# Will this change to a Trainium2 kernel pass its check?

The kernel runs 3 model parts in a row (gemma, jetmoe, whisper) on the 8 cores of one Trainium2 chip. It is written with Tile and Bass and kept as a source tree under src/, which a build step joins into one file. The check builds it, runs it in the instruction-level simulator with the race detector on, and compares the outputs with a reference. The source before the change passes.

## The change

~~~diff
--- a/src/common/norms.py
+++ b/src/common/norms.py
@@ -1,4 +1,5 @@
-from src.common.hw import AF, ALU, AX
+from src.common.hw import ACT, AF, ALU, AX, P
+from src.common.products import product, take
 def square_sum(nc, values, total, junk, root=None):
     how = {} if root is None else dict(scale=root)
     return nc.scalar.activation(out=junk, in_=values, func=AF.Square, accum_out=total, **how)
@@ -11,6 +12,18 @@
         accum_out=scratch[:, 0:1],
     )
     power(nc, out, scratch[:, 0:1], minus_half)
+def share_row(k, column, row, rows, exchange):
+    ps = k.psum("row", [1, P])
+    product(k.nc, ps[:], column, k.c.ident32[:])
+    written = take(k.nc, ACT, row, ps[:])
+    exchange.gather_rows(rows, row)
+    return written
+def rsqrt_of_rows(k, use, rows, eight, out, eps):
+    ps = k.psum(use, [P, 1])
+    product(k.nc, ps[:], rows[eight, :], k.c.ones32[eight, 0:1])
+    k.nc.vector.tensor_scalar_add(out[:, 0:1], ps[:], eps)
+    power(k.nc, out[:, 1:2], out[:, 0:1], k.c.minus_half[:])
+    return out[:, 1:2]
 def rsqrt_by_root(nc, out, squares, width, eps, scratch):
     nc.scalar.activation(out=scratch, in_=squares, func=AF.Sqrt, scale=1.0 / width, bias=eps)
     nc.vector.reciprocal(out, scratch)
--- a/src/gemma/body.py
+++ b/src/gemma/body.py
@@ -21,7 +21,7 @@
     transpose_x(k, t, (0, 1), DVE)
     transpose_x(k, t, (2,), ACT)
 def load_up(k):
-    load_first_group(k, "w_up", k.last_half)
+    load_first_group(k, "w_up", k.last_row)
 def load_second_group(k):
     load_gate_up(k, 1, k.last_x1T)
 STAGES = dict(
@@ -31,7 +31,7 @@
 def tokens(k, **stages):
     return {f"{name}{t}": stage(k, t) for name, stage in stages.items() for t in range(NT)}
 def prologue(k):
-    received = [*k.k_raw, *k.v, *k.mixT, *k.shares.values(), *k.h_main, *k.h_rest]
+    received = [*k.k_raw, *k.v, *k.mixT, k.rows, *k.shares, *k.h_main, *k.h_rest]
     k.ex = open_exchange(k, received, 24, 6, "a")
     load_attention(k)
     load_first_group(k, "w_gate", None)
@@ -59,15 +59,15 @@
     make_gains(k)
     steps = tokens(k, o=output_projection) | {"a3": k.a3}
     order = """
-        warm:7:4 a3 o0 load_up a3* o0* share:0:y o1 o1* share:1:y o2 o2* share:2:y warm:5:5 residual:0 input:0 share:0:x
-        o3 o3* share:3:y residual:1 input:1 share:1:x warm:4:5 residual:2 input:2 share:2:x
+        warm:7:4 a3 o0 a3* o0* o1 share:0:y load_up o1* o2 share:1:y o2* warm:5:5 residual:0 o3 share:2:y input:0
+        share:0:x o3* residual:1 share:3:y warm:6:5 input:1 share:1:x warm:4:5 residual:2
     """
     play(k, order, STAGES, steps)
 def first_units(k):
     k.hidden_tiles()
     steps = tokens(k, s=mlp_scale) | {f"u{t}": gate_up(k, 0, t, t) for t in range(NT)}
     order = """
-        u0 residual:3 input:3 share:3:x load_second u0 u0 s0 u1 s0* u0* u1 s1 u1 s1* u1* u2 u2 u2 s2
+        u0 input:2 share:2:x u0 residual:3 u0 s0 input:3 share:3:x load_second u1 s0* u0* u1 s1 u1 s1* u1* u2 u2 u2 s2
     """
     play(k, order, STAGES, steps)
     load_gate_up(k, 2, None)
--- a/src/gemma/layer.py
+++ b/src/gemma/layer.py
@@ -65,9 +65,9 @@
             setattr(self, name, tile("mid", name, [P, NT], F32))
     def mlp_tiles(self):
         tile = self.tile
-        each = [(n, t) for n in "yx" for t in range(NT)]
-        self.shares = {(n, t): tile("mid", f"shares_{n}{t}", [P, N_CORES, 1], F32) for n, t in each}
-        self.added = {(n, t): tile("mid", f"added_{n}{t}", [P, N_CORES + 1], F32) for n, t in each}
+        self.row, self.rows = tile("mid", "row", [P, P], F32), tile("mid", "rows", [P, P], F32)
+        self.shares = [tile("mid", f"shares{t}", [P, N_CORES, 1], F32) for t in range(NT)]
+        self.added = [tile("mid", f"added{t}", [P, N_CORES + 1], F32) for t in range(NT)]
         self.r = [tile("late", f"r{t}", [P, 9], F32) for t in range(NT)]
         self.x1 = tile("late", "x1", [P, NT, COLS])
         self.x1T = [(tile("mid", f"x1T{t}", [P, 2, P]), tile("mid", f"x1r{t}", [16, 2, P])) for t in range(NT)]
--- a/src/gemma/oproj.py
+++ b/src/gemma/oproj.py
@@ -1,5 +1,5 @@
 from src.common.hw import ALU, BF16, DVE, P
-from src.common.norms import rsqrt_of_parts, square_sum
+from src.common.norms import rsqrt_of_parts, rsqrt_of_rows, share_row, square_sum
 from src.common.products import accumulate, combine, scaled_sum, take_blocks, take_scaled, transpose_all
 from src.common.vectors import TokenRow, feature_blocks, one_plus, spread
 from src.gemma.config import COLS, EPS, ROOT_D
@@ -11,21 +11,26 @@
     at = 6 + "yx".index(n)
     return k.r[t][:, at : at + 1]
 def share(k, t, n):
-    k.ex.gather(k.shares[n, t][:], mine(k, t, n))
+    if n == "x":
+        k.ex.gather(k.shares[t][:], mine(k, t, n))
+        return
+    at = 32 * t
+    k.last_row = share_row(k, mine(k, t, n), k.row[at : at + 1, :], k.rows[at : at + 8, :], k.ex)
 def mean_share(k, values, total):
     square_sum(k.nc, values, total, k.junk[:, 0 : values.shape[1]], ROOT_D)
 def output_projection(k, t):
     y = k.psum("y", [P, COLS], turn=t)
     pairs = [(k.mixT[t][:, i // 2, i % 2, :], k.wo[:, i, :]) for i in range(16)]
-    k.last_half = accumulate(k.nc, y[:], pairs[:8], stop=False)
+    accumulate(k.nc, y[:], pairs[:8], stop=False)
     yield
     accumulate(k.nc, y[:], pairs[8:], start=False)
     mean_share(k, y[:], mine(k, t, "y"))
     combine(k.nc, k.yg[t][:], y[:], k.g_a2[:], ALU.mult)
 def scale(k, t, n):
-    at = "yx".index(n)
-    r = k.r[t][:, at : at + 1]
-    rsqrt_of_parts(k.nc, r, k.shares[n, t][:, :, 0], EPS, k.added[n, t][:], k.c.minus_half[:])
+    if n == "y":
+        return rsqrt_of_rows(k, "sum_y", k.rows, slice(32 * t, 32 * t + 8), k.r[t][:, 0:2], EPS)
+    r = k.r[t][:, 2:3]
+    rsqrt_of_parts(k.nc, r, k.shares[t][:, :, 0], EPS, k.added[t][:], k.c.minus_half[:])
     return r
 def residual(k, t):
     r = scale(k, t, "y")
--- a/src/gemma/plan.py
+++ b/src/gemma/plan.py
@@ -25,7 +25,7 @@
 )
 BANKS = dict(
     xT=(0, 1, 6), rot=7, k=2, v=3, q=(4, 5), scores=6, pT=1, mix=7,
-    gain_a=7, y=(2, 3), x1T=0, r2=6,
+    gain_a=7, row=1, y=(2, 3), sum_y=0, x1T=0, r2=6,
     gate=(4, 2), up=(5, 3),
     gate_pipe=(0, 2, 4), up_pipe=(1, 3, 5),
     y2=(0, 1, 2, 3, 4, 5), sum_y2=7,
~~~

## Review

The change moves the y shares from a column gather to a row gather through PSUM banks row=1 and sum_y=0. This look asks where gather_rows, open_exchange and the names that the change touches stand in src/.

~~~text
$ grep -rnE 'gather_rows|open_exchange|def gather|rsqrt_of_parts|last_half|last_row|ident32|ones32' src
src/jetmoe/dispatch.py:26:def gathered(k):
src/jetmoe/dispatch.py:30:def gather_tile(k, b):
src/jetmoe/body.py:1:from src.common.exchange import open_exchange
src/jetmoe/body.py:25:def gathered_blocks(k, first, end):
src/jetmoe/body.py:48:    k.ex = open_exchange(k, remote, SENDS, 7, "a", patient=False)
src/jetmoe/body.py:121:    k.ex_root = open_exchange(k, k.finished, len(BATCHES), 0, "c")
src/whisper/cross_attn.py:70:def gather_cmix(k):
src/whisper/body.py:1:from src.common.exchange import open_exchange
src/whisper/body.py:50:    k.ex = open_exchange(k, received, SENDS, 1, "b", patient=False)
src/whisper/mlp.py:62:    transpose_all(k.nc, k.c.ident32[:80, :80], [(pt[:, m, :], k.x2f[:, m, :]) for m in range(2)])
src/whisper/mlp.py:100:def gather_output(k, seen):
src/whisper/columns.py:47:    scaled_sum(nc, junk[:], gr[:, 0:T], 1.0 / D, k.c.ident32[:T, :T], op=ALU.mult, accum_out=st[:, 1:2])
src/whisper/columns.py:55:def gather_x(k, half, dst):
src/whisper/self_attn.py:87:def gather_mixO(k):
src/whisper/self_attn.py:89:def gather_mixC(k):
src/gemma/body.py:1:from src.common.exchange import open_exchange
src/gemma/body.py:24:    load_first_group(k, "w_up", k.last_half)
src/gemma/body.py:35:    k.ex = open_exchange(k, received, 24, 6, "a")
src/gemma/body.py:89:    k.ex_out = open_exchange(k, [k.x1_own, *k.got, *k.next], 2 * NT + 1, 4, "c")
src/gemma/layer.py:96:            out=token[:], in_=self.c.ident32[:].rearrange("p (c i) -> p i c", i=OWN), axis=AX, op=ALU.add
src/gemma/qkv.py:13:    k.nc.scalar.activation(out=k.junk[:, 0:1], in_=k.c.ones32[:, 0:1], func=AF.Exp)
src/gemma/oproj.py:2:from src.common.norms import rsqrt_of_parts, square_sum
src/gemma/oproj.py:20:    k.last_half = accumulate(k.nc, y[:], pairs[:8], stop=False)
src/gemma/oproj.py:28:    rsqrt_of_parts(k.nc, r, k.shares[n, t][:, :, 0], EPS, k.added[n, t][:], k.c.minus_half[:])
src/gemma/oproj.py:45:    k.ex.gather_rows(k.h_rest[t][:], b[:])
src/common/constants.py:13:        self.nc.vector.memset(self._tile("ones32", [P, P], F32), 1.0)
src/common/constants.py:23:        self.nc.vector.tensor_copy(self._tile("ident32", [P, P], F32), self.ident[:])
src/common/vectors.py:34:        self.ident, self.ones = (k.c.ident32, k.c.ones32) if exact else (k.c.ident, k.c.ones)
src/common/exchange.py:5:def open_exchange(k, outs, sends, lanes, stream, patient=True):
src/common/exchange.py:45:    def gather(self, dst, src):
src/common/exchange.py:47:    def gather_rows(self, dst, src):
src/common/exchange.py:104:def gather_over_cores(tc, part, whole):
src/common/exchange.py:108:    exchange.gather_rows(x[:, cols], rows)
src/common/norms.py:7:def rsqrt_of_parts(nc, out, parts, eps, scratch, minus_half):
~~~

The grep put gather_rows at src/common/exchange.py line 47, open_exchange at line 5, and share_row stands only in the change. This read asks how gather_rows sends and how the number of sends is counted.

~~~text
$ cat -n src/common/exchange.py | sed -n '1,80p'
1	from concourse.kernels.custom_comms import collective
2	from src.common.hw import ALL, ALU, N_CORES, POOL
3	from src.common.topology import arms, increments_to_root
4	RING = 34
5	def open_exchange(k, outs, sends, lanes, stream, patient=True):
6	    program = k.program
7	    n = sends + lanes if program.exchanges else RING
8	    assert sends + lanes <= RING
9	    program.exchanges += 1
10	    block = k.tc.collective(replica_groups=ALL, shared_outs=[o[:] for o in outs], sems=n, stream=stream)
11	    return Exchange(k.tc, block, n - sends - lanes, sends, patient)
12	class Exchange:
13	    def __init__(self, tc, block, spare, sends, patient):
14	        self.tc, self.block, self.patient = tc, block, patient
15	        self.cc = block.__enter__()
16	        slots = list(self.cc.sems)[spare:]
17	        self.arrivals, self.lanes = slots[:sends], slots[sends:]
18	        self.unread = []
19	    def _begin(self, tracked):
20	        lane = None
21	        if tracked:
22	            lane = self.lanes.pop(0)
23	            self.lanes.append(lane)
24	            while self.patient and any(u[0] is lane for u in self.unread):
25	                self._settle_oldest()
26	        return self.arrivals.pop(0), lane
27	    def _sent(self, lane=None, count=0, srcs=()):
28	        if lane is not None:
29	            self.unread.append((lane, count, list(srcs)))
30	        if self.block is not None:
31	            self.block.__exit__(None, None, None)
32	            self.block = None
33	    def meet(self, *outs):
34	        self.cc.wait_entry_barrier(synchronizes=[o[:] for o in outs])
35	        self._sent()
36	    def everyone(self, dst, src, repeat=None, tracked=True, later=False, **pattern):
37	        arrived, lane = self._begin(tracked)
38	        if repeat is not None:
39	            pattern["repeat"] = repeat
40	        inc = self.cc.remote_dma_broadcast_einops(dst, src, remote_sem=arrived, local_sem=lane, **pattern)
41	        self._sent(lane, self.tc.nc.gpsimd.remote_dma_broadcast_local_sem_inc, [src])
42	        if later:
43	            return arrived, inc, dst
44	        self.arrive((arrived, inc, dst))
45	    def gather(self, dst, src):
46	        self.everyone(dst, src, _pattern("R p -> S p R", src))
47	    def gather_rows(self, dst, src):
48	        self.everyone(dst, src, _pattern("R p -> S (R p)", src))
49	    def scatter(self, dst, src, **how):
50	        return self.everyone(dst, src, rearrange=_pattern("R (S i) -> S i R", src), **how)
51	    def scatter_rows(self, dst, src, **how):
52	        sizes = dict(i=src.shape[0] // N_CORES)
53	        return self.everyone(dst, src, rearrange=_pattern("R (S i) -> S (R i)", src), sizes=sizes, **how)
54	    def scatter_blocks(self, dst, src, **how):
55	        i, blocks = src.shape[0] // N_CORES, src.rearrange("p (c f) -> p c f", c=N_CORES)
56	        return self.everyone(dst, blocks, rearrange="R (S i) c f -> S (c i) R f", sizes=dict(i=i), **how)
57	    def arrive(self, arrival):
58	        slot, inc, dst = arrival
59	        self.cc.wait_inc(slot, inc, acquire=[dst])
60	    def pair(self, moves):
61	        arrived, lane = self._begin(True)
62	        share = 16 // len(moves(0))
63	        for core in arms(self.tc, [POOL]):
64	            self.cc.remote_dma_fused(
65	                [
66	                    core.transfer(core.rank ^ flip, range(n * share, (n + 1) * share), pieces, arrived)
67	                    for n, (flip, pieces) in enumerate(moves(core.rank % 2))
68	                ],
69	                local_sem=lane,
70	            )
71	        every = [piece for parity in range(2) for _, pieces in moves(parity) for piece in pieces]
72	        self._sent(lane, 16, [src for _, src in every])
73	        self.cc.wait_inc(arrived, 16, acquire=[dst for dst, _ in every])
74	    def to_root(self, parts):
75	        arrivals = [self._begin(False)[0] for _ in parts]
76	        for core in arms(self.tc, [POOL]):
77	            for arrived, (slot, src, landing) in zip(arrivals, parts):
78	                if core.rank:
79	                    how = dict(dma_engine_mask=core.engines_to(0), **core.target(0))
80	                    self.cc.remote_dma(slot(core.rank), src, remote_sem=arrived, local_sem=None, **how)
~~~

The grep put the opening of gemma's exchange k.ex at src/gemma/body.py line 35, with 24 sends and 6 lanes. This read asks in what order the stages of the old body stand and which tiles are handed to the exchange as received.

~~~text
$ cat -n src/gemma/body.py | sed -n '1,80p'
1	from src.common.exchange import open_exchange
2	from src.common.hw import ACT, DVE, P
3	from src.common.order import play, run
4	from src.common.products import keep_warm
5	from src.common.vectors import one_plus
6	from src.gemma.attention import attend
7	from src.gemma.config import KD, NT
8	from src.gemma.down import down, finish, make_gain, send_x1
9	from src.gemma.loads import (
10	    load_attention, load_columns, load_down, load_first_group, load_gate_up, load_owned_gain,
11	)
12	from src.gemma.mlp import gate_up, gate_up_pipeline
13	from src.gemma.oproj import make_gains, mlp_input, mlp_scale, output_projection, residual, share
14	from src.gemma.qkv import (
15	    input_scale, input_stats, load_tables, make_mask, project_k, project_q, project_v, rotary_tables, rotate_k,
16	    transpose_x,
17	)
18	def x_on_dve(k, t):
19	    transpose_x(k, t, range(3), DVE)
20	def x_on_both(k, t):
21	    transpose_x(k, t, (0, 1), DVE)
22	    transpose_x(k, t, (2,), ACT)
23	def load_up(k):
24	    load_first_group(k, "w_up", k.last_half)
25	def load_second_group(k):
26	    load_gate_up(k, 1, k.last_x1T)
27	STAGES = dict(
28	    warm=keep_warm, x=x_on_dve, xx=x_on_both, stats=input_stats, scale=input_scale, rotate=rotate_k,
29	    share=share, residual=residual, input=mlp_input, load_up=load_up, load_second=load_second_group,
30	)
31	def tokens(k, **stages):
32	    return {f"{name}{t}": stage(k, t) for name, stage in stages.items() for t in range(NT)}
33	def prologue(k):
34	    received = [*k.k_raw, *k.v, *k.mixT, *k.shares.values(), *k.h_main, *k.h_rest]
35	    k.ex = open_exchange(k, received, 24, 6, "a")
36	    load_attention(k)
37	    load_first_group(k, "w_gate", None)
38	    k.c.make_ones()
39	    load_tables(k)
40	    load_columns(k)
41	    k.c.make_zeros()
42	    keep_warm(k, 9, 7)
43	    k.c.make_identity()
44	    make_mask(k)
45	    k.ga = one_plus(k, "mid", "ga", k.ga_raw[:], [P, KD])
46	    k.c.make_identity32()
47	    play(k, "x:0 stats:0 warm:4:4 xx:1 stats:1 scale:0", STAGES)
48	def attention(k):
49	    steps = tokens(k, q=project_q, a=attend)
50	    for u in range(2):
51	        steps |= {f"k{u}": project_k(k, u), f"v{u}": project_v(k, u), f"rot{u}": rotary_tables(k, u)}
52	    order = """
53	        k0* rot0 warm:7:4 v0* xx:2 rot0* xx:3 stats:2 stats:3 rotate:0 k1* scale:1 v1* rot1
54	        q0* rot1* q1 a0 q1* a0 q2 a1 a0* rotate:1 q2* a1 q3 q3 a1* a2 q3* a2 a3 a2*
55	    """
56	    play(k, order, STAGES, steps)
57	    k.a3 = steps["a3"]
58	def projection_and_norm(k):
59	    make_gains(k)
60	    steps = tokens(k, o=output_projection) | {"a3": k.a3}
61	    order = """
62	        warm:7:4 a3 o0 load_up a3* o0* share:0:y o1 o1* share:1:y o2 o2* share:2:y warm:5:5 residual:0 input:0 share:0:x
63	        o3 o3* share:3:y residual:1 input:1 share:1:x warm:4:5 residual:2 input:2 share:2:x
64	    """
65	    play(k, order, STAGES, steps)
66	def first_units(k):
67	    k.hidden_tiles()
68	    steps = tokens(k, s=mlp_scale) | {f"u{t}": gate_up(k, 0, t, t) for t in range(NT)}
69	    order = """
70	        u0 residual:3 input:3 share:3:x load_second u0 u0 s0 u1 s0* u0* u1 s1 u1 s1* u1* u2 u2 u2 s2
71	    """
72	    play(k, order, STAGES, steps)
73	    load_gate_up(k, 2, None)
74	    load_down(k)
75	    load_owned_gain(k)
76	    play(k, "u3 s2* u2* u3 s3 u3 s3* u3*", STAGES, steps)
77	    k.ex.settle()
78	    k.free("w0", "mix")
79	def other_units(k, between):
80	    for n in range(NT, 3 * NT):
~~~

The grep put a use of ident32 at src/gemma/layer.py line 96, and the diff shows the old shares in mlp_tiles. This read asks how the pools are laid out and where the row and rows tiles would be placed.

~~~text
$ cat -n src/gemma/layer.py | sed -n '1,80p'
1	from src.common.hw import ALU, AX, BF16, DVE, F32, N_CORES, P
2	from src.common.products import take
3	from src.common.program import Layer
4	from src.gemma.config import COLS, D, FC, HD, KD, NG, NT, OWN, T
5	from src.gemma.plan import BANKS, REGIONS
6	class Gemma(Layer):
7	    def __init__(self, program, out):
8	        super().__init__(program, "gemma", out, REGIONS, BANKS)
9	        self.w_all, self.w_main = {}, {}
10	        self.own_rows = self.nc.dram_tensor("gemma_own_rows", [T, COLS], BF16)
11	        self.spare = None
12	        self.weight_tiles()
13	        self.attention_tiles()
14	        self.mlp_tiles()
15	    def weight_tiles(self):
16	        tile = self.tile
17	        self.ga_raw = tile("mid", "ga_raw", [P, KD])
18	        self.rot_raw = tile("w1", "rot_raw", [P, 2, NT, P])
19	        self.x = [tile("x", f"x{t}", [P, D]) for t in range(NT)]
20	        self.wq = tile("w_in", "wq", [P, KD, HD])
21	        self.wk = tile("w_in", "wk", [P, KD, P])
22	        self.wv = tile("w_in", "wv", [P, KD, P])
23	        self.wo = tile("wo", "wo", [P, 16, COLS])
24	        self.xs = tile("mid", "xs", [P, NT, COLS])
25	        self.g2_raw = tile("w1", "g2_raw", [1, COLS])
26	        self.g_m2_raw = tile("rows", "g_m2_raw", [P, COLS])
27	        self.gm_raw = tile("mid", "gm_raw", [P, 2])
28	        self.gr_raw = tile("mid", "gr_raw", [16, 2])
29	        self.w_rest = {name: tile("wr", f"{name}_rest", [P, 2, FC]) for name in ("w_gate", "w_up")}
30	        for name in ("w_gate", "w_up"):
31	            self.keep_columns(name, 0, tile("w0", f"{name}0", [P, 16, 384]))
32	    def keep_columns(self, name, g, w):
33	        self.w_all[name, g], self.w_main[name, g] = w, [w[:, :, P * j : P * j + P] for j in range(3)]
34	    def attention_tiles(self):
35	        tile = self.tile
36	        self.xT = [tile("xT", f"xT{u}", [P, KD, 256]) for u in range(2)]
37	        self.mixT = [tile("mix", f"mixT{t}", [P, N_CORES, 2, P]) for t in range(NT)]
38	        self.h_main = [tile("h2", f"h_main{t}", [P, 16, P]) for t in range(NT)]
39	        self.h_rest = [tile("h2", f"h_rest{t}", [P, 2, P]) for t in range(NT)]
40	        self.cs = tile("w1", "cs", [P, 3, T])
41	        self.rot = tile("w1", "rot", [P, 2, NT, P])
42	        self.k_mine = [tile("w2", f"k_mine{u}", [P, 256]) for u in range(2)]
43	        self.v_mine = [tile("w2", f"v_mine{u}", [P, 2, P]) for u in range(2)]
44	        self.k_raw = [tile("w1", f"k_raw{u}", [P, 2, 256]) for u in range(2)]
45	        self.kT = [tile("w1", f"kT{u}", [P, 2, 256]) for u in range(2)]
46	        self.v = [tile("w1", f"v{u}", [P, 2, 2, P]) for u in range(2)]
47	        self.tmp_k = [tile("w1", f"tmp_k{i}", [P, 2, 256]) for i in range(2)]
48	        self.tmp_q = [tile("w1", f"tmp_q{i}", [P, 2, P]) for i in range(2)]
49	        self.q_raw = [tile("w1", f"q_raw{i}", [P, 2, P]) for i in range(2)]
50	        self.qT = [tile("w2", f"qT{t}", [P, 2, P]) for t in range(NT)]
51	        self.mix = [tile("w2", f"mix{t}", [P, 2, P]) for t in range(NT)]
52	        self.att = [
53	            {
54	                "th": tile("w2", f"th{i}", [P, 384], F32),
55	                "p": tile("w2", f"p{i}", [P, 384]),
56	                "pT": tile("w2", f"pT{i}", [P, 3, P]),
57	                "st": tile("mid", f"st{i}", [P, 8], F32),
58	            }
59	            for i in range(2)
60	        ]
61	        self.yg = [tile("w2", f"yg{t}", [P, COLS], F32) for t in range(NT)]
62	        self.junk = tile("late", "junk", [P, COLS])
63	        self.junk_x = tile("w2", "junk_x", [P, D])
64	        for name in ("sx", "sx_eps", "ra"):
65	            setattr(self, name, tile("mid", name, [P, NT], F32))
66	    def mlp_tiles(self):
67	        tile = self.tile
68	        each = [(n, t) for n in "yx" for t in range(NT)]
69	        self.shares = {(n, t): tile("mid", f"shares_{n}{t}", [P, N_CORES, 1], F32) for n, t in each}
70	        self.added = {(n, t): tile("mid", f"added_{n}{t}", [P, N_CORES + 1], F32) for n, t in each}
71	        self.r = [tile("late", f"r{t}", [P, 9], F32) for t in range(NT)]
72	        self.x1 = tile("late", "x1", [P, NT, COLS])
73	        self.x1T = [(tile("mid", f"x1T{t}", [P, 2, P]), tile("mid", f"x1r{t}", [16, 2, P])) for t in range(NT)]
74	        self.r2 = tile("mid", "r2", [P, NT, P], F32)
75	        self.diag = tile("mid", "diag", [P, 2, P])
76	        gate = tile("mid", "gate", [P, 3, P], F32)
77	        self.gu = [
78	            {"gate": gate, "gelu": tile("mid", f"gelu{i}", [P, 3, P]), "up": tile("mid", f"up{i}", [P, 3, P])}
79	            for i in range(2)
80	        ]
~~~

The grep put a read of the shares at src/gemma/oproj.py line 28. This read asks who reads the shares, and what residual and input do afterwards.

~~~text
$ cat -n src/gemma/oproj.py | sed -n '1,75p'
1	from src.common.hw import ALU, BF16, DVE, P
2	from src.common.norms import rsqrt_of_parts, square_sum
3	from src.common.products import accumulate, combine, scaled_sum, take_blocks, take_scaled, transpose_all
4	from src.common.vectors import TokenRow, feature_blocks, one_plus, spread
5	from src.gemma.config import COLS, EPS, ROOT_D
6	def make_gains(k):
7	    k.g_a2 = one_plus(k, "mid", "g_a2", spread(k, k.g2_raw[:], "gain_a")[:], [P, COLS])
8	    k.gm = one_plus(k, "mid", "gm", k.gm_raw[:], [P, 2])
9	    k.gr = one_plus(k, "mid", "gr", k.gr_raw[:], [16, 2])
10	def mine(k, t, n):
11	    at = 6 + "yx".index(n)
12	    return k.r[t][:, at : at + 1]
13	def share(k, t, n):
14	    k.ex.gather(k.shares[n, t][:], mine(k, t, n))
15	def mean_share(k, values, total):
16	    square_sum(k.nc, values, total, k.junk[:, 0 : values.shape[1]], ROOT_D)
17	def output_projection(k, t):
18	    y = k.psum("y", [P, COLS], turn=t)
19	    pairs = [(k.mixT[t][:, i // 2, i % 2, :], k.wo[:, i, :]) for i in range(16)]
20	    k.last_half = accumulate(k.nc, y[:], pairs[:8], stop=False)
21	    yield
22	    accumulate(k.nc, y[:], pairs[8:], start=False)
23	    mean_share(k, y[:], mine(k, t, "y"))
24	    combine(k.nc, k.yg[t][:], y[:], k.g_a2[:], ALU.mult)
25	def scale(k, t, n):
26	    at = "yx".index(n)
27	    r = k.r[t][:, at : at + 1]
28	    rsqrt_of_parts(k.nc, r, k.shares[n, t][:, :, 0], EPS, k.added[n, t][:], k.c.minus_half[:])
29	    return r
30	def residual(k, t):
31	    r = scale(k, t, "y")
32	    scaled_sum(k.nc, k.x1[:, t, :], k.yg[t][:], r, k.xs[:, t, :])
33	    mean_share(k, k.x1[:, t, :], mine(k, t, "x"))
34	def mlp_input(k, t):
35	    nc, ident = k.nc, k.c.ident[:]
36	    main, rest = feature_blocks(k.x1[:, t, 0:256], 2), feature_blocks(k.x1[:, t, 256:288], 2)
37	    ps = k.psum("x1T", [P, 4, P], BF16)
38	    transpose_all(nc, ident, [(ps[:, j, :], main[:, j, :]) for j in range(2)])
39	    transpose_all(nc, ident, [(ps[0:16, 2 + j, :], rest[:, j, :]) for j in range(2)])
40	    a, b = k.x1T[t]
41	    take_blocks(nc, DVE, a, ps[:, 0:2, :], k.gm)
42	    k.ex.everyone(k.h_main[t][:].rearrange("p (R j) q -> p R j q", j=2), a[:], "R p j q -> S p R j q")
43	    for j in range(2):
44	        k.last_x1T = take_scaled(nc, DVE, b[:, j, :], ps[0:16, 2 + j, :], k.gr[:, j : j + 1])
45	    k.ex.gather_rows(k.h_rest[t][:], b[:])
46	def mlp_scale(k, t):
47	    row, r = TokenRow(k, "r2", [k.diag[:, n, :] for n in range(2)]), scale(k, t, "x")
48	    row.diagonal(r)
49	    row.remainder(r)
50	    yield
51	    row.spread()
52	    row.keep(k.r2[:, t, :], DVE)
~~~

The change adds two banks, row at 1 and sum_y at 0, to the table in src/gemma/plan.py. This read asks which other uses stand in banks 0 and 1 and how the pools are sized.

~~~text
$ cat -n src/gemma/plan.py | sed -n '1,80p'
1	from src.common.arena import SLOT, area
2	REGIONS = dict(
3	    late=area("A", 0, 4416),
4	    rows=area("B"),
5	    mid=area("C"),
6	    x=area("D0"),
7	    xT=area("D1"),
8	    w_in=area("D2"),
9	    mix=area("D3"),
10	    wo=area("E"),
11	    h2=area("F"),
12	    wr=area("G"),
13	    w0=area("H0"),
14	    w1=area("H1"),
15	    w2=area("H2"),
16	    w_down=area("D0 D1 D2", 0, 41472),
17	    x1_own=area("D2", 15872, 2304),
18	    hid=area("E"),
19	    sums=area("C", 2 * SLOT, 1152),
20	    pair=area("H2", 0, 2304),
21	    got=area("F"),
22	    parts=area("G"),
23	    own=area("D0", 0, 4608),
24	    next=area("H2", 4736, 18432),
25	)
26	BANKS = dict(
27	    xT=(0, 1, 6), rot=7, k=2, v=3, q=(4, 5), scores=6, pT=1, mix=7,
28	    gain_a=7, y=(2, 3), x1T=0, r2=6,
29	    gate=(4, 2), up=(5, 3),
30	    gate_pipe=(0, 2, 4), up_pipe=(1, 3, 5),
31	    y2=(0, 1, 2, 3, 4, 5), sum_y2=7,
32	)
~~~

The exchange, body, layer, oproj and plan lines show the sends of the shares and of the MLP input, the stage orders around them and the banks. Hazards named: mid region C growing into sums, partition start 96 for matmul, row slices in remote sends, banks 0 and 1, and lane settling. The arena supplies SLOT and area to the plan. This read asks how area C and SLOT are sized.

~~~text
$ cat -n src/common/arena.py | sed -n '1,75p'
1	from math import prod
2	from src.common.hw import BANK, BF16, BYTES, F32
3	SBUF_BYTES = 212832
4	GRAIN = 32
5	SLOT = 8192
6	AREAS = dict(
7	    constants=2080,
8	    A=4576,
9	    B=3840,
10	    C=17984,
11	    D0=18432,
12	    D1=18432,
13	    D2=18432,
14	    D3=18432,
15	    E=9216,
16	    F=18432,
17	    G=9216,
18	    H0=24576,
19	    H1=24576,
20	    H2=24576,
21	)
22	def area(names, at=0, size=None):
23	    order, names = list(AREAS), names.split()
24	    first = order.index(names[0])
25	    assert order[first : first + len(names)] == names, names
26	    whole = sum(AREAS[name] for name in names)
27	    size = whole - at if size is None else size
28	    assert at + size <= whole, (names, at, size)
29	    return sum(AREAS[name] for name in order[:first]) + at, size
30	assert sum(AREAS.values()) <= SBUF_BYTES
31	class Arena:
32	    def __init__(self, sbuf, psum):
33	        self.sbuf, self.psum = sbuf, psum
34	        self.live = []
35	        self.held = {}
36	        self.banks = 0
37	    def place(self, owner, lo, hi, name, shape, dtype):
38	        for a, b, other, tile in self.live:
39	            assert hi <= a or b <= lo, f"{owner} {name} [{lo}, {hi}) would land on {other} {tile} [{a}, {b})"
40	        self.live.append((lo, hi, owner, name))
41	        return self.sbuf.tile(list(shape), dtype, name=f"{owner[0]}_{name}", offset=lo)
42	    def release(self, owner):
43	        self.live = [one for one in self.live if one[2] != owner]
44	    def bank(self, bank, shape, dtype, name):
45	        n = -(-prod(shape[1:]) * BYTES[dtype] // BANK)
46	        taken = self.held.keys() & set(range(bank, bank + n))
47	        assert not taken, f"{name} on banks {taken}, which {self.held} hold"
48	        self.banks += 1
49	        return self.psum.tile(list(shape), dtype, name=f"{name}_{self.banks}", offset=bank * BANK)
50	class Map:
51	    def __init__(self, arena, layer, regions, banks=()):
52	        self.arena, self.layer, self.regions, self.banks = arena, layer, regions, dict(banks)
53	        self.used = dict.fromkeys(regions, 0)
54	    def tile(self, region, name, shape, dtype=BF16):
55	        (base, size), at = self.regions[region], self.used[region]
56	        n = (prod(shape[1:]) * BYTES[dtype] + GRAIN - 1) // GRAIN * GRAIN
57	        assert at + n <= size, f"{self.layer} {region} is full at {name}: {at} + {n} > {size}"
58	        self.used[region] = at + n
59	        return self.arena.place((self.layer, region), base + at, base + at + n, name, shape, dtype)
60	    def free(self, *regions):
61	        for region in regions:
62	            self.used[region] = 0
63	            self.arena.release((self.layer, region))
64	    def close(self):
65	        self.free(*self.regions)
66	        self.let_go()
67	    def hold(self, banks, shape, dtype=F32):
68	        tiles = [self.arena.bank(bank, shape, dtype, f"{self.layer}_held") for bank in banks]
69	        self.arena.held |= dict.fromkeys(banks, self.layer)
70	        return tiles
71	    def let_go(self, *banks):
72	        for bank in banks or [bank for bank, layer in self.arena.held.items() if layer == self.layer]:
73	            del self.arena.held[bank]
74	    def bank(self, use, shape, dtype=F32, turn=0):
75	        banks = self.banks[use] if isinstance(use, str) else use
~~~

Area C holds 17984 bytes and sums begins at 2*8192 in it. This read asks when mid is freed and what follows the mid tiles.

~~~text
$ cat -n src/gemma/layer.py | sed -n '78,125p'
78	            {"gate": gate, "gelu": tile("mid", f"gelu{i}", [P, 3, P]), "up": tile("mid", f"up{i}", [P, 3, P])}
79	            for i in range(2)
80	        ]
81	    def hidden_tiles(self):
82	        self.free("wo", "x", "xT", "w_in")
83	        self.hid = {(t, g): self.tile("hid", f"hid{t}{g}", [P, 3, P]) for t in range(NT) for g in range(NG)}
84	        self.w_down = [self.tile("w_down", f"w_down{n}", [P, D]) for n in range(FC // P)]
85	    def output_tiles(self):
86	        self.free("h2", "w2", "wr", "mid")
87	        tile = self.tile
88	        self.x1_own = tile("x1_own", "x1_own", [P, NT, COLS])
89	        self.got = [tile("got", f"got{t}", [P, N_CORES, COLS]) for t in range(NT)]
90	        self.parts = [tile("parts", f"part{i}", [P, D]) for i in range(2)]
91	        self.y2, self.pair = tile("sums", "y2", [P, COLS], F32), tile("pair", "pair", [P, 2, COLS], F32)
92	        self.next = [tile("next", f"next{t}", [P, D]) for t in range(NT)]
93	        self.rows_out = [tile("rows", f"row_out{t}", [P, COLS]) for t in range(NT)]
94	        token = tile("rows", "token", [P, OWN], F32)
95	        self.nc.vector.tensor_reduce(
96	            out=token[:], in_=self.c.ident32[:].rearrange("p (c i) -> p i c", i=OWN), axis=AX, op=ALU.add
97	        )
98	        self.same = tile("rows", "same", [P, N_CORES, OWN], F32)
99	        every = token[:].rearrange("p (c i) -> p c i", c=1).to_broadcast([P, N_CORES, OWN])
100	        take(self.nc, DVE, self.same[:], every)
101	    def own_tile(self):
102	        self.free("w_down", "hid")
103	        self.own = self.tile("own", "own", [P, D])
~~~

Two new matmuls use fp32 operands whose start partition is 0, 32, 64 or 96. This look asks what the docs say of partition starts and of fp32 matmul.

~~~text
$ grep -rnE 'start partition|starting partition|partition 96|0, 32|32, 64|tile_position|base partition' docs
(library or docs, not printed)
~~~

The lines closed one point: docs/trainium-docs/engines/01-tensor-engine.md line 431 derives tile rows at 0, 32, 64, 96. The loads of w_up now wait on k.last_row, an ACT copy, where a matmul stood. This look asks how load_first_group uses the instruction it is given and who else uses such an argument.

~~~text
$ grep -rnE 'load_first_group|def load|after|wait_for|depend|k\.last' src/gemma
src/gemma/body.py:10:    load_attention, load_columns, load_down, load_first_group, load_gate_up, load_owned_gain,
src/gemma/body.py:23:def load_up(k):
src/gemma/body.py:24:    load_first_group(k, "w_up", k.last_half)
src/gemma/body.py:25:def load_second_group(k):
src/gemma/body.py:26:    load_gate_up(k, 1, k.last_x1T)
src/gemma/body.py:37:    load_first_group(k, "w_gate", None)
src/gemma/loads.py:12:def load_columns(k):
src/gemma/loads.py:15:def load_attention(k):
src/gemma/loads.py:30:def load_owned_gain(k):
src/gemma/loads.py:35:def load_first_group(k, name, after):
src/gemma/loads.py:36:    k.stream.section(f"ld_{name}", [main_rows(k, name, k.w_all[name, 0], slice(0, 384), 2)], after=after)
src/gemma/loads.py:42:def load_gate_up(k, g, after):
src/gemma/loads.py:48:    k.stream.section(f"ld_gu{g}", loads, after=after)
src/gemma/loads.py:49:def load_down(k):
src/gemma/qkv.py:12:def load_tables(k):
src/gemma/oproj.py:20:    k.last_half = accumulate(k.nc, y[:], pairs[:8], stop=False)
src/gemma/oproj.py:44:        k.last_x1T = take_scaled(nc, DVE, b[:, j, :], ps[0:16, 2 + j, :], k.gr[:, j : j + 1])
~~~

The after argument of load_first_group goes to k.stream.section, per src/gemma/loads.py line 36. A new hazard: sum_y (4 bytes a partition) shares bank 0 with x1T, whose rest columns begin at byte 512. This look asks how the library orders tiles placed over one bank.

~~~text
$ grep -rnE '(PSUM|psum) bank.*(order|depend|race|engine|access|conflict)|overlapping tile|tiles? (that|which) overlap|overlap.*releas|releas.*overlap' lib/concourse
(library or docs, not printed)
~~~

The grep pointed to lib/concourse/tile_autobufs.py line 3791. This read asks whether a dependency on an earlier tile takes the whole tile or only shared bytes, which matters for sum_y against x1T and row against pT.

~~~text
$ cat -n lib/concourse/tile_autobufs.py | sed -n '3750,3829p'
(library or docs, not printed)
~~~

Whether these lines cover tiles placed by offset, as arena.py places them, stays open; a sum_y placed after x1T likely waits for its last use. Also open are the treatment of a one-partition source, and mlp.py, which was not read. Does the changed kernel pass?

## Verdict

1. The y share becomes a row: product into PSUM bank 1, ACT copy to k.row, gather_rows into eight partitions of k.rows, matmul with ones32 into bank 0. Column gathers and DVE sums did this before.
2. Memory: mid loses four 32-byte shares and four 64-byte added tiles and gains two 512-byte tiles, 640 more. Arena.place and Map.tile assert any overlap or overflow; the tile shapes read likely leave room in the 17984 bytes of C.
3. Banks: sum_y covers only the start of x1T's bank, and row only part of pT's. The order with the earlier tiles of these banks likely holds.
4. Partition starts 0, 32, 64 and 96: the tensor engine page, line 431, accepts them.
5. Sends keep their order and number; lanes settle as before (exchange.py lines 19 to 26). Row slices are disjoint, k.rows is among the received tiles, and settle precedes the freeing of mid.
6. The w_up load waits on an earlier ACT copy that follows the product; the wait points backward. Each residual follows its share, so no cycle is seen.
7. Open: the treatment of a one-partition source, and gate_up in mlp.py, unread. Both are weighed as likely harmless.

Forecast: passes.

## The check

~~~text
tile_stack_gemma_jetmoe_whisper_b.py: 50 modules, 3152 lines
Relative error of output 0 in the simulator: 8.000e-03
Relative error of output 1 in the simulator: 9.048e-03
Relative error of output 2 in the simulator: 1.019e-02
1 passed
~~~

## What the pass rests on

The check answers yes: the changed kernel passed, with relative errors near 1e-2. The next point is which wait carries the row exchange. This look asks where wait_inc and the duties of its acquire argument are defined in lib/concourse/tile.py.

~~~text
$ grep -rnE 'def wait_inc|acquire: |acquire=|def settled|never waited|not waited' lib/concourse/tile.py
(library or docs, not printed)
~~~

Another point is whether row or sum_y shares a bank with a tile that is still accumulating. This read asks when the tiles of gate_up are placed and when they are last read, between which residual:3 stands in the new order.

~~~text
$ cat -n src/gemma/mlp.py | sed -n '1,50p'
1	from src.common.hw import AF, ALU, P
2	from src.common.products import accumulate, combine
3	from src.common.sync import in_turn, section
4	from src.gemma.config import KD
5	NAMES = ("gate", "up")
6	def pairs(k, name, g, t, j):
7	    f = P * (3 * g + j)
8	    w, rest = k.w_main[f"w_{name}", g][j], k.w_rest[f"w_{name}"]
9	    main = [(w[:, kk, :], k.h_main[t][:, kk, :]) for kk in range(16)]
10	    return main + [(rest[:, kk, f : f + P], k.h_rest[t][:, kk, :]) for kk in range(KD - 16)]
11	def evacuation(k, ps, g, t, n):
12	    nc, b, h = k.nc, k.gu[n % 2], k.hid[t, g]
13	    r2 = k.r2[:, t : t + 1, :].to_broadcast([P, 3, P])
14	    return (
15	        lambda: combine(nc, b["gate"][:], ps["gate"][:], r2, ALU.mult),
16	        lambda: nc.scalar.activation(out=b["gelu"][:], in_=b["gate"][:], func=AF.Gelu_apprx_tanh),
17	        lambda: combine(nc, b["up"][:], ps["up"][:], r2, ALU.mult),
18	        lambda: combine(nc, h[:], b["gelu"][:], b["up"][:], ALU.mult),
19	    )
20	def gate_up(k, g, t, n):
21	    ps = {name: k.psum(name, [P, 3, P], turn=n) for name in NAMES}
22	    for j in range(3):
23	        for name in NAMES:
24	            accumulate(k.nc, ps[name][:, j, :], pairs(k, name, g, t, j))
25	        yield
26	    for step in evacuation(k, ps, g, t, n):
27	        step()
28	def gate_up_pipeline(k, g, t, n):
29	    nc = k.nc
30	    ps = {name: k.psum(name + "_pipe", [P, 3, P], turn=n) for name in NAMES}
31	    b, h = k.gu[n % 2], k.hid[t, g]
32	    pe, dve, act = k.sems.engines("pe", "dve", "act")
33	    scale_gate, gelu, scale_up, multiply = evacuation(k, ps, g, t, n)
34	    with section(k.tc, f"gate_up{n}") as done:
35	        done(pe, 2, *(k.w_all[f"w_{name}", g] for name in NAMES), *k.w_rest.values(), k.h_main[t], k.h_rest[t])
36	        done(dve, 1, ps["gate"])
37	        done(dve, 2, ps["up"], k.r2)
38	        done(act, 1, b["gate"])
39	        done(dve, 3, b["gelu"], b["up"], h)
40	        for name in NAMES:
41	            for j in range(3):
42	                last = accumulate(nc, ps[name][:, j, :], pairs(k, name, g, t, j))
43	            last.then_inc(pe, 1)
44	        in_turn(pe, [(nc.vector, scale_gate, dve)])
45	        in_turn(dve, [(nc.scalar, gelu, act)])
46	        in_turn(pe, [(nc.vector, scale_up, dve)], first=1)
47	        nc.vector.wait_ge(act, 1)
48	        in_turn(dve, [(nc.vector, multiply, dve)], first=1)
~~~

Lines 20 to 27 of src/gemma/mlp.py place both tiles before the first products and read them after the last; their banks in plan.py, (4, 2) and (5, 3), are not those of row and sum_y. The grep pointed to lib/concourse/tile.py line 727. This read asks what a wait with a different acquire list leaves unordered.

~~~text
$ cat -n lib/concourse/tile.py | sed -n '727,806p'
(library or docs, not printed)
~~~

The docstring answers: when acquire names buffers that the peers wrote, what this core later reads or writes in them comes after the arrivals. This patch keeps send, slot and count but names the local row instead of the received rows. Does the matmul of rsqrt_of_rows then read k.rows without an order?

The acquire of the eight received rows, made by gather_rows through arrive in src/common/exchange.py line 59, guards the matmul in rsqrt_of_rows: it ties that PE read of k.rows to the arrivals from the peers. The wait itself executes nothing on Pool, so if it names the sent row instead, its acquire list no longer ties the matmul to the arrivals. The peers' writes into k.rows then have no order with the read, and the race detector should report RaceCondition on the rows tile.

~~~diff
--- a/src/common/norms.py
+++ b/src/common/norms.py
@@ -16,7 +16,8 @@
     ps = k.psum("row", [1, P])
     product(k.nc, ps[:], column, k.c.ident32[:])
     written = take(k.nc, ACT, row, ps[:])
-    exchange.gather_rows(rows, row)
+    arrived, inc, _ = exchange.everyone(rows, row, "R p a -> S (R p) a", later=True)
+    exchange.arrive((arrived, inc, row))
     return written
 def rsqrt_of_rows(k, use, rows, eight, out, eps):
     ps = k.psum(use, [P, 1])
~~~

Data race: the build goes through, and the race detector likely stops the run with RaceCondition between a remote DMA write into the rows tile and the PE matmul of rsqrt_of_rows that reads it.

~~~text
tile_stack_gemma_jetmoe_whisper_b.py: 50 modules, 3153 lines
E   concourse.bass_interp.WorkerRaceCondition: Worker process crashed during simulation: 1 (exit code 1), 2 (exit code 1), 3 (exit code 1), 4 (exit code 1), 6 (exit code 1), 7 (exit code 1), 8 (exit code 1)
E   Worker 1 raised bass_rust.RaceCondition: Multi-core race on gemma_rows_179: prior op issued by core 2, current op issued by core 0 (detected on core 0)
E   READ(gemma_rows_179) without proper synchronization with prior op WRITE(gemma_rows_179) that updates collective_12_88 to 2, but this READ only waited on collective_12_88 >= 0.
E   Prior Instruction I-2048 :  PL RemoteDMABroadcastHostgenTriggerAnt wait:S[Activation_88]>=45 out=[dt.float32@gemma_rows_179_set:[[128, 8], [1, 128]]] in=[dt.float32@gemma_row_178_set:[[128, 1], [1, 128]]] contiguous_bytes=512 remote_sem=137 remote_sem_name=collective_12_88 local_sem_update=SyncUpdate(sync_type='semaphore', id=155, ant_name='collective_30_88', update_mode='sem-add-imm', update_value=16, update_reg=None) src_stride_d=0 src_stride_i=0 src_stride_j=0 dst_stride_s=262144 dst_stride_i=0 dst_stride_j=0 dim_i=1 dim_j=1 dst_shared=False cce=0 cce_dtype=0 replica_group_size=8 port_peer_only=False  layer=timed_kernel
E   Current Instruction I-2110 :  PE Matmult out=[dt.float32@gemma_sum_y_46_2109_set:[[1, 128], [1, 1]]] in=[dt.float32@shared_ones32_336_set:[[128, 8], [1, 1]], dt.float32@gemma_rows_179_set:[[128, 8], [1, 128]]] start_tensor_calc=True stop_tensor_calc=True tile_size=(32, 128) tile_position=(0, 0)  update:S[PE_88]+=6 layer=timed_kernel
E   Prior WRITE AP: PhysicalAccessPattern(ap=[[128, 1], [1, 128]], offset=256, dtype=dt.float32, dynamic_ap_info=None, memref='gemma_rows_179', memsetref='gemma_rows_179_set', shape_register=None, bass_ap=None)
E   Current READ AP: PhysicalAccessPattern(ap=[[128, 8], [1, 128]], offset=0, dtype=dt.float32, dynamic_ap_info=None, memref='gemma_rows_179', memsetref='gemma_rows_179_set', shape_register=None, bass_ap=None)
E   Shadow view of prior WRITE:612
E   Shadow view of current READ:674
E   Prior Instruction Traceback:
E     File "test_sim_stack_gemma_jetmoe_whisper_b.py", line 1161, in test_tile_stack_gemma_jetmoe_whisper_b
E       _rtest()
E     File "test_sim_stack_gemma_jetmoe_whisper_b.py", line 867, in test_tile_stack_gemma_jetmoe_whisper_b
E       _ret = tile_stack_gemma_jetmoe_whisper_b_kernel(tc, ins, outs)
E     File "src/main.py:11, in tile_stack_gemma_jetmoe_whisper_b_kernel
E       schedule__schedule(common_program__Program(tc, ins, outs, sbuf, psum))
E     File "src/schedule.py:24, in schedule__schedule
E       gemma_body__projection_and_norm(gemma)
E     File "src/gemma/body.py:65, in gemma_body__projection_and_norm
E       common_order__play(k, order, gemma_body__STAGES, steps)
E     File "src/common/order.py:17, in common_order__play
E       stages[name](k, *(int(arg) if arg.isdigit() else arg for arg in args))
E     File "src/gemma/oproj.py:18, in gemma_oproj__share
E       k.last_row = common_norms__share_row(k, gemma_oproj__mine(k, t, n), k.row[at : at + 1, :], k.rows[at : at + 8, :], k.ex)
E     File "src/common/norms.py:19, in common_norms__share_row
E       arrived, inc, _ = exchange.everyone(rows, row, "R p a -> S (R p) a", later=True)
E     File "src/common/exchange.py:40, in everyone
E       inc = self.cc.remote_dma_broadcast_einops(dst, src, remote_sem=arrived, local_sem=lane, **pattern)
E     File "concourse/tile.py", line 989, in remote_dma_broadcast_einops
E     File "concourse/bass.py", line 830, in remote_dma_broadcast_einops
E   Current Instruction Traceback:
E     File "test_sim_stack_gemma_jetmoe_whisper_b.py", line 1161, in test_tile_stack_gemma_jetmoe_whisper_b
E       _rtest()
E     File "test_sim_stack_gemma_jetmoe_whisper_b.py", line 867, in test_tile_stack_gemma_jetmoe_whisper_b
E       _ret = tile_stack_gemma_jetmoe_whisper_b_kernel(tc, ins, outs)
E     File "src/main.py:11, in tile_stack_gemma_jetmoe_whisper_b_kernel
E       schedule__schedule(common_program__Program(tc, ins, outs, sbuf, psum))
E     File "src/schedule.py:24, in schedule__schedule
...
E     File "src/common/products.py:6, in common_products__accumulate
E       last = nc.tensor.matmul(out, lhsT, rhs, start=start and n == 0, stop=stop and n == len(pairs) - 1, **how)
E   caused by RuntimeError: in instruction I-2110: OpDebugInfo(OpDebugInfoData { op_name: None, tensorizer_id: None, filename: Some("tile_stack_gemma_jetmoe_whisper_b.py"), lineno: Some(551), bass_funcname: Some("common_products__accumulate"), kernel_name: Some("test_tile_stack_gemma_jetmoe_whisper_b:timed_kernel"), 
E   (The other workers' errors are in this exception's `raised`, and on stderr.)
1 failed
~~~

## Why

In the changed kernel, gather_rows in src/common/exchange.py goes through everyone and arrive, which passes the destination slice of k.rows to cc.wait_inc as acquire. That version passed. The broken version kept the send and the count but named the sent row in acquire. The detector then raised RaceCondition on gemma_rows_179: core 0's PE matmul into sum_y read eight rows, among them one that core 2's remote DMA had written, having waited on collective_12_88 only for >= 0, while that write raised it to 2. The runs do not isolate the banks, the region sizes or the stage order.

To carry away: in the versions that passed, the share gathers named their received buffer in acquire, and with the sent row named instead for the row gather, the read of k.rows raced.

Read before the verdict: src/common/exchange.py:1-80, src/gemma/body.py:1-80, src/gemma/layer.py:1-80, src/gemma/oproj.py:1-75, src/gemma/plan.py:1-80, src/common/arena.py:1-75, src/gemma/layer.py:78-125, lib/concourse/tile_autobufs.py:3750-3829.
